# Will this change to a Trainium2 kernel pass its check?

The kernel runs 3 model parts in a row (bertb, ebf, cerebras) on the 8 cores of one Trainium2 chip. It is written with Tile and Bass and kept as a source tree under src/, which a build step joins into one file. The check builds it, runs it in the instruction-level simulator with the race detector on, and compares the outputs with a reference. The source before the change passes.

## The change

~~~diff
--- a/src/bertb/attend.py
+++ b/src/bertb/attend.py
@@ -19,7 +19,7 @@
         nc.tensor.wait_ge(att["mx"], j - 1)
     for b in range(2):
         key = 640 * half + 320 * b
-        op = nc.tensor.matmul(banks[:, b, 0:320], k.t[f"q{head}"][0:64, q : q + m], k.t[f"k{head}"][0:64, key : key + 320], start=True, stop=True)
+        op = nc.tensor.matmul(banks[:, b, 0:320], k.t[f"q{head}"][:, q : q + m], k.t[f"k{head}"][:, key : key + 320], start=True, stop=True)
     op.then_inc(att["sc"], 1)
     nc.vector.wait_ge(att["sc"], j + 1)
     nc.vector.tensor_reduce(k.t["pm"][0:m, j % 8 : j % 8 + 1], banks[:, :, 0:320], AX.XY, ALU.max).then_inc(att["mx"], 1)
@@ -109,7 +109,8 @@
     nc, s = k.nc, k.s
     nc.tensor.wait_ge(s.act, n.act)
     nc.tensor.wait_ge(s.dve, n.dve)
-    nc.tensor.wait_ge(s.pool, n.pool)
+    nc.tensor.wait_ge(s.pool, 12)
+    nc.scalar.preload_act_table_set("natural_log_exp_and_others")
     nc.scalar.wait_ge(s.pe, n.pe)
     nc.vector.wait_ge(s.pe, n.pe)
     nc.vector.memset(k.t["mixa"][:, T:], 0.0)
@@ -140,6 +141,7 @@
 def windows_of_a(k, n):
     nc, s, t = k.nc, k.s, k.t
     nc.gpsimd.wait_ge(s.att["mv"], 3)
+    nc.gpsimd.wait_ge(s.pool, n.pool)
     send = t["send"][0:64]
     nc.gpsimd.tensor_copy(send[:, :, 0:64], t["mixa"][:, 0:SEG0].rearrange("p (r q) -> p r q", r=8)).then_inc(s.pool, 1)
     segs = windows(t["mixa"], SEG0 - 4, 40).rearrange("p (g r) q -> p g r q", g=3)
--- a/src/bertb/ffn.py
+++ b/src/bertb/ffn.py
@@ -12,6 +12,7 @@
     nc, s, t = k.nc, k.s, k.t
     wo = [k.u[f"bertb_wo{h}"] for h in range(2)]
     nc.tensor.wait_ge(s.first["own"], 64)
+    nc.tensor.wait_ge(s.first["rows0"], 32)
     nc.tensor.wait_ge(s.att["mx"], 2 * 16)
     for i in ORDER:
         m = TILES[i][1]
--- a/src/bertb/load.py
+++ b/src/bertb/load.py
@@ -1,23 +1,23 @@
 from concourse import bass
 from src.bertb.config import D, SEG0, SEGS, WIN
 from src.bertb.plan import B_DOWN, B_O
-from src.common import vec
-def rows_act(k):
+def first_act(k):
     nc, s, rows = k.nc, k.s, k.t["rows0"]
+    for i, name in enumerate(("bertb_w_q", "bertb_w_k", "bertb_w_v")):
+        nc.scalar.dma_start(out=k.t["wraw"][:, i], in_=k.ins[name][:, :].rearrange("(k p) n -> p k n", p=128)).then_inc(s.first["wqkv"], 16)
     for i, name in enumerate(("bertb_b_q", "bertb_b_k", "bertb_b_v")):
         nc.scalar.dma_start(out=rows[0:1, 192 * i : 192 * i + 192], in_=bass.AP(k.ins[name], 0, [[192, 1], [1, 192]])).then_inc(s.first["row"], 16)
-    for col, name in ((B_O, "bertb_b_o"), (B_DOWN, "bertb_b_down")):
-        nc.scalar.dma_start(out=rows[0:1, col : col + D], in_=bass.AP(k.ins[name], 0, [[D, 1], [1, D]])).then_inc(s.first["row"], 16)
-    vec.load(nc, s, k.ins, k.t["vec_rows"])
-    for i, name in enumerate(("bertb_g_m", "bertb_b_m")):
-        nc.scalar.dma_start(out=k.t["gm_bm"][:, i, :], in_=bass.AP(k.ins[name], 0, [[0, 120], [1, D]])).then_inc(s.first["bcast"], 16)
 def first_sync(k):
-    nc, s, x = k.nc, k.s, k.ins["bertb_x"]
-    for i, name in enumerate(("bertb_w_q", "bertb_w_k", "bertb_w_v")):
-        nc.sync.dma_start(out=k.t["wraw"][:, i], in_=k.ins[name][:, :].rearrange("(k p) n -> p k n", p=128)).then_inc(s.first["wqkv"], 16)
-    tiles = x[:, :].rearrange("(t p) d -> p t d", p=128)
+    nc, s = k.nc, k.s
+    tiles = k.ins["bertb_x"][:, :].rearrange("(t p) d -> p t d", p=128)
     for i in range(5):
         nc.sync.dma_start(out=k.t["xs"][:, 2 * i : 2 * i + 2, :], in_=tiles[:, 2 * i : 2 * i + 2, :]).then_inc(s.first[f"x{i}"], 16)
+def rows_sync(k):
+    nc, s = k.nc, k.s
+    for col, name in ((B_O, "bertb_b_o"), (B_DOWN, "bertb_b_down")):
+        nc.sync.dma_start(out=k.t["rows0"][0:1, col : col + D], in_=bass.AP(k.ins[name], 0, [[D, 1], [1, D]])).then_inc(s.first["rows0"], 16)
+    for i, name in enumerate(("bertb_g_m", "bertb_b_m")):
+        nc.sync.dma_start(out=k.t["gm_bm"][:, i, :], in_=bass.AP(k.ins[name], 0, [[0, 120], [1, D]])).then_inc(s.first["bcast"], 16)
 def own_sync(k, pid):
     nc, s, x, own, pad = k.nc, k.s, k.ins["bertb_x"], k.t["own"], k.dram["xpad"]
     last = SEG0 + 256 * (SEGS - 1) - 4
--- a/src/bertb/output.py
+++ b/src/bertb/output.py
@@ -8,7 +8,4 @@
         for g in range(3):
             row = 512 + 256 * g + 32 * rank
             to_rank0(out[row : row + 32, :], y0[40 * g + 4 : 40 * g + 36, 1, :], "out0")
-        if rank == 0:
-            k.nc.gpsimd.wait_ge(k.s.rx["out0"], SENDS * sum(exchange.engines(r) for r in range(8)))
-        k.nc.gpsimd.wait_ge(k.s.tx, exchange.ARRIVED + SENDS * exchange.engines(rank))
 
--- a/src/bertb/plan.py
+++ b/src/bertb/plan.py
@@ -10,11 +10,11 @@
         ("xT", [128, 6, PAD], BF16, 15360),
         ("wraw", [128, 3, 6, 192], BF16, 30816),
         ("wab", [128, 3, 6, 128], BF16, 37728),
-        ("ka", [65, T], BF16, 42336),
-        ("kb", [65, T], BF16, 44896),
-        ("qa", [65, T], BF16, 47456),
+        ("ka", [128, T], BF16, 42336),
+        ("kb", [128, T], BF16, 44896),
+        ("qa", [128, T], BF16, 47456),
         ("qbn", [64, PAD], BF16, 50016),
-        ("qb", [65, 8 * HALF], BF16, 52608),
+        ("qb", [128, 8 * HALF], BF16, 52608),
         ("vab", [128, 10, 2, 128], BF16, 54080),
         ("recv", [128, 8, LOC], BF16, 59200),
         ("rows0", [1, 2496], BF16, 62144),
--- a/src/bertb/project.py
+++ b/src/bertb/project.py
@@ -3,27 +3,35 @@
 from src.bertb.plan import AB, RAW
 from src.common.types import ACT, ALU
 CHUNKS = ((0, 512), (512, 512), (1024, 256))
-SELECT = 16
+SELECT = 12
+def frames(k, n):
+    nc, s, t = k.nc, k.s, k.t
+    nc.gpsimd.wait_ge(s.pool, n.pool)
+    for name in ("qa", "ka", "kb", "qb"):
+        nc.gpsimd.memset(t[name][64:128, :], 0.0).then_inc(s.pool, 1)
+    nc.gpsimd.wait_ge(s.pool, n.pool + 4)
+    for head in range(2):
+        nc.gpsimd.memset(t["vab"][:, :, head, HEAD:], 1.0).then_inc(s.pool, 1)
+    nc.gpsimd.wait_ge(s.pool, n.pool + 6)
+    for name in ("ka", "kb"):
+        nc.gpsimd.memset(t[name][64:65, :], 1.0).then_inc(s.pool, 1)
+    return n._replace(pool=n.pool + 8)
 def select(k, n):
     nc, s, t = k.nc, k.s, k.t
     h, not_h = 0, 1
-    nc.vector.memset(t["ka"][64:65, :], 1.0).then_inc(s.dve, 1)
-    nc.vector.memset(t["kb"][64:65, :], 1.0).then_inc(s.dve, 1)
-    for head in range(2):
-        nc.vector.memset(t["vab"][:, :, head, HEAD:], 1.0).then_inc(s.dve, 1)
     raw = t["rows0"][0:1, RAW:AB].rearrange("p (i c) -> p i c", i=3)
     ab = t["rows0"][0:1, AB : AB + 384].rearrange("p (i c) -> p i c", i=3)
     par = t["par"]
     pairs = [(t["wab"][:, i], t["wraw"][:, i], 128) for i in range(3)] + [(ab, raw, 1)]
     nc.vector.wait_ge(s.dve, n.dve)
     nc.vector.wait_ge(s.first["wqkv"], 48)
-    nc.vector.wait_ge(s.first["row"], 80)
+    nc.vector.wait_ge(s.first["row"], 48)
     for out, src, p in pairs:
         nc.vector.tensor_scalar(out[:, :, 0:64], src[:, :, 0:64], par[0:p, not_h : not_h + 1], None, ALU.mult).then_inc(s.dve, 1)
     for out, src, p in pairs:
         nc.vector.tensor_copy(out[:, :, 64:128], src[:, :, 64:128]).then_inc(s.dve, 1)
     for i, (out, src, p) in enumerate(pairs):
-        nc.vector.wait_ge(s.dve, n.dve + 5 + i)
+        nc.vector.wait_ge(s.dve, n.dve + 1 + i)
         nc.vector.scalar_tensor_tensor(out[:, :, 0:64], src[:, :, 128:192], par[0:p, h : h + 1], out[:, :, 0:64], ALU.mult, ALU.add).then_inc(s.dve, 1)
     return n._replace(dve=n.dve + SELECT)
 def transposes(k, n, lo, hi):
@@ -47,7 +55,7 @@
 def groups_before(i):
     return i + 3 * (i // 4)
 def evacs(i):
-    return i // 2 + 1 + 3 * (i // 4)
+    return i // 2 + 1 + 3 * (i // 4) + (SELECT if i % 2 == 0 and i >= 4 else 0)
 def chunk(k, n, c):
     nc, s, t = k.nc, k.s, k.t
     lo, size = CHUNKS[c]
@@ -57,14 +65,14 @@
         g = 3 * c + j
         bank = 4 + g % 4
         pe = n.pe + done + g + 1
-        before = n._replace(act=n.act + done // 2 + g, dve=n.dve + done // 2 + g)
+        before = n._replace(act=n.act + done // 2 + g, dve=n.dve + SELECT + done // 2 + g)
         if j == 0:
             nc.tensor.wait_ge(s.act, before.act)
             nc.tensor.wait_ge(s.dve, before.dve)
         elif g >= 4:
             was = n.act + min(4 * ((g - 4) // 3) + 4, 10) // 2 + g - 3
             nc.tensor.wait_ge(s.act, was)
-            nc.tensor.wait_ge(s.dve, was - n.act + n.dve)
+            nc.tensor.wait_ge(s.dve, was - n.act + n.dve + SELECT)
         if j < 2:
             w = 1 - j
             ps = k.arena.bank(bank, 128, size)
@@ -94,11 +102,12 @@
             nc.scalar.copy(out[64:128], v[64:128]).then_inc(s.act, 1)
 def emit(k, n):
     k.nc.tensor.wait_ge(k.s.pool, 4)
-    k.nc.tensor.wait_ge(k.s.dve, n.dve)
     for c in range(3):
         transposes(k, n, 4 * c, min(4 * c + 4, 10))
+        if c == 0:
+            select(k, n._replace(dve=n.dve + 2))
         chunk(k, n, c)
-    return n._replace(pe=n.pe + 19, act=n.act + 14, dve=n.dve + 14)
+    return n._replace(pe=n.pe + 19, act=n.act + 14, dve=n.dve + 14 + SELECT)
 def half_of_b(k, n):
     nc, s, par = k.nc, k.s, k.t["par"]
     nc.vector.memset(k.t["qbn"][:, T:], 0.0).then_inc(s.dve, 1)
--- a/src/cerebras/output.py
+++ b/src/cerebras/output.py
@@ -1,13 +1,10 @@
 from src.cerebras.config import COLS
 from src.common import exchange
 SENDS = 2
-def send(k, n, sent):
+def send(k, n):
     k.nc.gpsimd.wait_ge(k.s.dve, n.dve)
     k.nc.gpsimd.wait_ge(k.s.act, n.act)
     for rank, to_rank0 in exchange.arms(k):
         for i in range(2):
             to_rank0(k.dram["y2"][128 * i : 128 * i + 128, COLS * rank : COLS * rank + COLS], k.t["y2"][:, i, :], "out2")
-        if rank == 0:
-            k.nc.gpsimd.wait_ge(k.s.rx["out2"], SENDS * sum(exchange.engines(r) for r in range(8)))
-        k.nc.gpsimd.wait_ge(k.s.tx, sent(rank) + SENDS * exchange.engines(rank))
 
--- a/src/cerebras/plan.py
+++ b/src/cerebras/plan.py
@@ -24,7 +24,7 @@
             ("qb_raw", [128, T], BF16, 12448),
             ("qb2", [128, 128], BF16, 12960),
             ("vc", [128, 2, T], BF16, 13216),
-            ("mask", [128, 3, T], BF16, 74048),
+            ("mask", [128, 3, T], BF16, 28320),
             ("prob2", [128, 3, T], BF16, 14240),
             ("prob2T", [128, 3, 2, 128], BF16, 15776),
             ("mix_own", [128, 384], BF16, 17312),
--- a/src/common/consts.py
+++ b/src/common/consts.py
@@ -17,8 +17,9 @@
             ("stat", [128, 32], F32, 3968),
         ],
     )
+def load_id(nc, s, t):
+    nc.sync.dma_start(out=t["pid"][:], in_=bass.AP(nc.partition_id_tensor, 0, [[0, 128], [1, 1]])).then_inc(s.first["pid"], 16)
 def emit(nc, s, n, t):
-    nc.sync.dma_start(out=t["pid"][:], in_=bass.AP(nc.partition_id_tensor, 0, [[0, 128], [1, 1]])).then_inc(s.first["pid"], 16)
     nc.vector.memset(t["vec_rows"][:], 0.0).then_inc(s.dve, 1)
     nc.vector.memset(t["ones"][:], 1.0).then_inc(s.dve, 1)
     nc.vector.memset(t["par"][:, 4:5], -0.5).then_inc(s.dve, 1)
--- a/src/common/exchange.py
+++ b/src/common/exchange.py
@@ -16,6 +16,13 @@
                 out_ap=out, in_ap=in_, remote_sem=k.s.rx[sem], local_sem=k.s.tx, pid=to.pnc, routing_id=to.rid, dma_engine_mask=mask
             )
         yield rank, send
+def finish(k, broadcasts, sends):
+    for arm in k.nc.gpsimd.switch_core_id(n=128):
+        rank = arm.logical % N_CORE
+        if rank == 0:
+            for sem, count in sends:
+                k.nc.gpsimd.wait_ge(k.s.rx[sem], count * sum(engines(r) for r in range(N_CORE)))
+        k.nc.gpsimd.wait_ge(k.s.tx, ARRIVED * broadcasts + engines(rank) * sum(count for _, count in sends))
 def engines(rank):
     return 16 if rank < 4 else 8
 
--- a/src/common/sems.py
+++ b/src/common/sems.py
@@ -12,7 +12,7 @@
     tx: object
 ATT = ("sc", "mx", "nm", "rw", "rc", "st", "ex", "av", "mv")
 RX = ("mix0", "key0", "key1", "val0", "val1", "hand", "mix2", "row2", "stat2", "sum2", "out0", "out1", "out2", "seg2")
-FIRST = ("pid", "wqkv", "x0", "x1", "x2", "x3", "x4", "vec", "row", "xpad", "own", "bcast", "pbpad", "row1", "row2", "vec2", "xs2", "ebf_bias0", "ebf_bias1")
+FIRST = ("pid", "wqkv", "x0", "x1", "x2", "x3", "x4", "vec", "row", "rows0", "xpad", "own", "bcast", "pbpad", "row1", "row2", "vec2", "xs2", "ebf_bias0", "ebf_bias1")
 def alloc(tc):
     new = tc.alloc_semaphore
     return Sems(
--- a/src/common/vec.py
+++ b/src/common/vec.py
@@ -16,11 +16,11 @@
         c += n
     raise KeyError(name)
 def load(nc, s, ins, rows):
-    nc.scalar.wait_ge(s.dve, 1)
+    nc.sync.wait_ge(s.dve, 1)
     for name, n in COLUMNS:
         if name and name not in BY_CORE:
             c = column(name)
-            nc.scalar.dma_start(out=rows[c % 128 : c % 128 + n, c // 128, :], in_=bass.AP(ins[name], 0, [[128, n], [1, 128]])).then_inc(
+            nc.sync.dma_start(out=rows[c % 128 : c % 128 + n, c // 128, :], in_=bass.AP(ins[name], 0, [[128, n], [1, 128]])).then_inc(
                 s.first["vec"], 16
             )
 def transpose(nc, s, n, arena, rows, ident, vec, bank):
--- a/src/ebf/gate.py
+++ b/src/ebf/gate.py
@@ -4,13 +4,13 @@
 from src.common.vec import column
 from src.ebf.config import CH, EPS, LOC
 ORDER = tuple(range(12, 24)) + tuple(range(12))
-SUM_AT, SQ_AT = 18, 24
+SUM_AT = 18
 def up(k, n):
     nc, s, t = k.nc, k.s, k.t
     bias = cols(t["vec"], column("ebf_b_in"), 24)
     for i, h in enumerate(ORDER):
         if i == SUM_AT:
-            sum_channels(k, n, t["uT"], 4, n.act + 12)
+            sum_channels(k, n)
             center(k, n)
         w = k.u[f"ebf_in{h // 6}"]
         if h % 6 == 0:
@@ -25,15 +25,12 @@
         nc.scalar.wait_ge(s.pe, n.pe + i + 1 + (i >= SUM_AT))
         dst = t["uT"][:, h - 12, :] if h >= 12 else t["aT"][:, h, :]
         nc.scalar.activation(out=dst, in_=ps, func=ACT.Gelu_apprx_tanh, bias=bias[h]).then_inc(s.act, 1)
-    nc.tensor.wait_ge(s.dve, n.dve + 3)
-    sum_channels(k, n, t["sq"], 5, 0)
     scale(k, n)
-    return n._replace(pe=n.pe + 26, act=n.act + 24, dve=n.dve + 19, pool=n.pool + 1)
-def sum_channels(k, n, x, bank, act):
-    if act:
-        k.nc.tensor.wait_ge(k.s.act, act)
+    return n._replace(pe=n.pe + 27, act=n.act + 24, dve=n.dve + 20, pool=n.pool + 1)
+def sum_channels(k, n):
+    k.nc.tensor.wait_ge(k.s.act, n.act + 12)
     ones = k.t["ones"][:, 0:128]
-    accumulate(k.nc, k.arena.bank(bank, 128, LOC), [(ones, x[:, c, :]) for c in range(12)]).then_inc(k.s.pe, 1)
+    accumulate(k.nc, k.arena.bank(4, 128, LOC), [(ones, k.t["uT"][:, c, :]) for c in range(12)]).then_inc(k.s.pe, 1)
 def everywhere(stat):
     return stat.unsqueeze(1).broadcast_to([128, 12, LOC])
 def center(k, n):
@@ -46,17 +43,25 @@
     nc.vector.tensor_tensor(t["sq"][:], t["cT"][:], t["cT"][:], ALU.mult).then_inc(s.dve, 1)
 def scale(k, n):
     nc, s, t = k.nc, k.s, k.t
+    nc.tensor.wait_ge(s.dve, n.dve + 3)
+    var = k.arena.bank(5, LOC, 1)
+    accumulate(nc, var, [(t["sq"][:, c, :], t["ones"][:, 0:1]) for c in range(12)]).then_inc(s.pe, 1)
     nc.vector.wait_ge(s.pe, n.pe + 26)
-    nc.vector.tensor_scalar(t["mean_g"][:], k.arena.bank(5, 128, LOC), 1.0 / CH, EPS, ALU.mult, ALU.add).then_inc(s.dve, 1)
+    nc.vector.tensor_scalar(t["var_g"][:, 0:1], var, 1.0 / CH, EPS, ALU.mult, ALU.add).then_inc(s.dve, 1)
     nc.gpsimd.wait_ge(s.dve, n.dve + 4)
-    nc.gpsimd.tensor_tensor(t["rstd_g"][:], t["mean_g"][:], t["par"][:, 4:5].broadcast_to([128, LOC]), ALU.pow).then_inc(s.pool, 1)
+    nc.gpsimd.tensor_tensor(t["var_g"][:, 1:2], t["var_g"][:, 0:1], t["par"][0:LOC, 4:5], ALU.pow).then_inc(s.pool, 1)
     nc.vector.wait_ge(s.pool, n.pool + 1)
-    nc.vector.tensor_tensor(t["cT"][:], t["cT"][:], everywhere(t["rstd_g"][:]), ALU.mult).then_inc(s.dve, 1)
+    nc.vector.tensor_scalar(t["diag_g"][:], t["ident"][0:LOC, 0:LOC], t["var_g"][:, 1:2], None, ALU.mult).then_inc(s.dve, 1)
+    nc.tensor.wait_ge(s.dve, n.dve + 5)
+    rstd = k.arena.bank(4, 128, LOC)
+    accumulate(nc, rstd, [(t["ones_f"][0:LOC, :], t["diag_g"][:])]).then_inc(s.pe, 1)
+    nc.vector.wait_ge(s.pe, n.pe + 27)
+    nc.vector.tensor_tensor(t["cT"][:], t["cT"][:], everywhere(rstd), ALU.mult).then_inc(s.dve, 1)
     gain, bias = cols(t["vec"], column("ebf_g_s"), 12), cols(t["vec"], column("ebf_b_s"), 12)
-    nc.vector.wait_ge(s.dve, n.dve + 5)
+    nc.vector.wait_ge(s.dve, n.dve + 6)
     for c in range(12):
         nc.vector.tensor_scalar(t["uT"][:, c, :], t["cT"][:, c, :], gain[c], bias[c], ALU.mult, ALU.add).then_inc(s.dve, 1)
-    nc.vector.wait_ge(s.dve, n.dve + 17)
+    nc.vector.wait_ge(s.dve, n.dve + 18)
     for side, edge in ((2, slice(0, 4)), (3, slice(LOC - 4, LOC))):
         nc.vector.tensor_scalar(t["uT"][:, :, edge], t["uT"][:, :, edge], t["par"][:, side : side + 1], None, ALU.mult).then_inc(s.dve, 1)
 
--- a/src/ebf/output.py
+++ b/src/ebf/output.py
@@ -1,13 +1,10 @@
 from src.common import exchange
 SENDS = 3
-def send(k, n, sent):
+def send(k, n):
     k.nc.gpsimd.wait_ge(k.s.dve, n.dve)
     k.nc.gpsimd.wait_ge(k.s.act, n.act)
     for rank, to_rank0 in exchange.arms(k):
         for g in range(3):
             row = 256 * g + 32 * rank
             to_rank0(k.dram["y1"][row : row + 32, :], k.t["y1"][32 * g : 32 * g + 32, :], "out1")
-        if rank == 0:
-            k.nc.gpsimd.wait_ge(k.s.rx["out1"], SENDS * sum(exchange.engines(r) for r in range(8)))
-        k.nc.gpsimd.wait_ge(k.s.tx, sent(rank) + SENDS * exchange.engines(rank))
 
--- a/src/ebf/plan.py
+++ b/src/ebf/plan.py
@@ -9,7 +9,7 @@
 PE_VALUES = PE_KEYS + 6
 PE_QUERIES = PE_VALUES + 2
 PE_GATE = PE_QUERIES + 6
-PE_CONV = PE_GATE + 26
+PE_CONV = PE_GATE + 27
 PE_GATE_OUT = PE_CONV + 3
 PE_ATTEND = PE_GATE_OUT + 6
 PE_PROJECT = PE_ATTEND + 2
@@ -34,10 +34,12 @@
             ("cT", [128, 12, LOC], BF16, 15392),
             ("sq", [128, 12, LOC], BF16, 18272),
             ("mean_g", [128, LOC], F32, 21152),
-            ("rstd_g", [128, LOC], F32, 21632),
+            ("var_g", [LOC, 2], F32, 21632),
+            ("diag_g", [LOC, LOC], F32, 27840),
             ("gated", [128, 12, MID], BF16, 22112),
             ("pairT", [128, 12, MID], BF16, 24576),
-            ("mT", [128, 12, OWN], BF16, 27040),
+            ("mT", [128, 12, OWN], BF16, 15392),
+            ("ones_f", [128, 128], F32, 27328),
             ("prob", [128, 2, D], BF16, 29344),
             ("probT", [128, 2, 6, 128], BF16, 32416),
             ("key_all", [128, 8, 6, OWN], BF16, 35648),
@@ -48,15 +50,15 @@
             ("key_own", [128, 6, OWN], BF16, 58496),
             ("value_own", [OWN, D], BF16, 59648),
             ("qT", [128, 6, LOC], BF16, 61184),
-            ("x2", [OWN, D], BF16, 62624),
-            ("xhat2", [OWN, D], BF16, 64160),
-            ("h2T", [128, 6, OWN], BF16, 65696),
-            ("hid1T", [128, 12, OWN], BF16, 66848),
-            ("y1", [OWN, D], BF16, 69152),
-            ("hand_all", [128, 8, 6, 32], BF16, 70688),
-            ("max_sum", [LOC, 24], F32, 73760),
-            ("sel", [LOC, OWN], BF16, 73856),
-            ("ha_own", [128, 6, OWN], BF16, 66848),
+            ("x2", [OWN, D], BF16, 62720),
+            ("xhat2", [OWN, D], BF16, 64256),
+            ("h2T", [128, 6, OWN], BF16, 65792),
+            ("hid1T", [128, 12, OWN], BF16, 66944),
+            ("y1", [OWN, D], BF16, 61184),
+            ("hand_all", [128, 8, 6, 32], BF16, 69248),
+            ("max_sum", [LOC, 24], F32, 27232),
+            ("sel", [LOC, OWN], BF16, 27040),
+            ("ha_own", [128, 6, OWN], BF16, 66944),
             ("xhat3", [32, D], BF16, 54080),
             ("hand_own", [128, 6, 32], BF16, 58496),
         ],
--- a/src/ebf/taps.py
+++ b/src/ebf/taps.py
@@ -3,6 +3,7 @@
 from src.ebf.config import LOC, own
 def gate(k, n):
     k.nc.gpsimd.wait_ge(k.s.dve, n.dve)
+    k.nc.gpsimd.wait_ge(k.s.pool, n.pool)
     diagonals(k, "dg7", column("ebf_taps"), 7)
     return n._replace(pool=n.pool + 12)
 def merge(k, n):
@@ -12,8 +13,9 @@
     diagonals(k, "dg3", column("ebf_merge_taps"), 3)
     return n._replace(pool=n.pool + 13)
 def select(k, n):
+    k.nc.gpsimd.memset(k.t["ones_f"][:], 1.0).then_inc(k.s.pool, 1)
     k.nc.gpsimd.tensor_copy(k.t["sel"][:].rearrange("p (g q) -> p g q", g=3), own(k.t["ident"][0:LOC, 0:LOC])).then_inc(k.s.pool, 1)
-    return n._replace(pool=n.pool + 1)
+    return n._replace(pool=n.pool + 2)
 def diagonals(k, out, first, taps):
     t, shape = k.t, [128, taps, 128]
     for c in range(12):
--- a/src/schedule.py
+++ b/src/schedule.py
@@ -36,15 +36,17 @@
 def bertb(k, pid):
     nc, s, t = k.nc, k.s, k.t
     n = Counts()
+    consts.load_id(nc, s, t)
+    load.first_act(k)
     load.first_sync(k)
     n = consts.emit(nc, s, n, t)
-    load.rows_act(k)
+    load.rows_sync(k)
     load.own_sync(k, pid)
-    nc.sync.wait_ge(s.dve, 1)
+    vec.load(nc, s, k.ins, t["vec_rows"])
     cer_load.columns(k, pid)
     ebf_load.position_bias(k)
     stream.load(nc, s, [u for u in k.u.values() if u.after <= bertb_plan.PE_OUT])
-    n = project.select(k, n)
+    n = project.frames(k, n)
     n = project.emit(k, n)
     n = project.half_of_b(k, n)
     n = vec.transpose(nc, s, n, k.arena, t["vec_rows"], t["ident"], t["vec"], 0)
@@ -64,14 +66,14 @@
     ffn.up(k, n)
     n = ffn.down(k, before_up)
     n = ffn.norm_m(k, n)
-    output.send(k, n)
+    n = taps.select(k, n)
     return n
 def ebf(k, n, pid):
     n = norm_in.emit(k, n)
-    n = taps.select(k, n)
     n = ebf_project.keys(k, n)
     n = ebf_project.values(k, n)
     ebf_project.send(k, n)
+    output.send(k, n)
     n = ebf_project.queries(k, n)
     n = gate.up(k, n)
     n = conv.taps(k, n)
@@ -86,11 +88,11 @@
     before_up = n
     mlp.up(k, n)
     n = mlp.down(k, before_up)
-    sent = lambda rank: exchange.ARRIVED * 5 + output.SENDS * exchange.engines(rank)
-    ebf_output.send(k, n, sent)
+    n = hand.emit(k, n)
+    ebf_output.send(k, n)
+    return n
+def cerebras(k, n, pid):
     n = cer_load.masks(k, n)
-    return hand.emit(k, n)
-def cerebras(k, n, pid):
     cer_load.residual(k, pid)
     n = cer_project.gains(k, n)
     n = cer_project.emit(k, n)
@@ -100,8 +102,8 @@
     n = cer_mlp.up(k, n)
     n = cer_mlp.down(k, n)
     n = cer_mlp.total(k, n)
-    sent = lambda rank: exchange.ARRIVED * 11 + (output.SENDS + ebf_output.SENDS) * exchange.engines(rank)
-    cer_output.send(k, n, sent)
+    cer_output.send(k, n)
+    exchange.finish(k, 11, (("out0", output.SENDS), ("out1", ebf_output.SENDS), ("out2", cer_output.SENDS)))
 def store(tc, outs, dram):
     nc = tc.nc
     with tc.If(nc.partition_id() == 0):
~~~

## Review

The change touches semaphores, memory offsets, engine orders and the ending waits across three phases. Where does src/ebf/plan.py place each tile?

~~~text
$ cat -n src/ebf/plan.py | sed -n '1,80p'
1	from concourse import bass
2	from src.bertb import plan as before
3	from src.common import arena as A
4	from src.common.stream import Unit, by_chunks
5	from src.common.types import BF16, F32
6	from src.ebf.config import D, LOC, MID, OWN
7	PE_NORM = before.PE_END
8	PE_KEYS = PE_NORM + 2
9	PE_VALUES = PE_KEYS + 6
10	PE_QUERIES = PE_VALUES + 2
11	PE_GATE = PE_QUERIES + 6
12	PE_CONV = PE_GATE + 26
13	PE_GATE_OUT = PE_CONV + 3
14	PE_ATTEND = PE_GATE_OUT + 6
15	PE_PROJECT = PE_ATTEND + 2
16	PE_MERGE = PE_PROJECT + 8
17	PE_NORM_M = PE_MERGE + 4
18	PE_UP = PE_NORM_M + 2
19	PE_DOWN = PE_UP + 12
20	PE_HAND = PE_DOWN + 1
21	PE_END = PE_HAND + 1
22	B_V, B_MERGE, B_DOWN = 0, 768, 1536
23	PB = 1552
24	def tensors(arena):
25	    diagonals = A.table(arena, A.DIAG, A.WORK, [("dg7", [128, 12, 7, 128], BF16, 0), ("dg3", [128, 12, 3, 128], BF16, 21504)])
26	    return diagonals | A.table(
27	        arena, A.WORK, A.END,
28	        [
29	            ("rows1", [1, 2304], BF16, 0),
30	            ("mixn", [128, D], BF16, 4608),
31	            ("mixT1", [128, 6, LOC], BF16, 6144),
32	            ("aT", [128, 12, LOC], BF16, 9632),
33	            ("uT", [128, 12, LOC], BF16, 12512),
34	            ("cT", [128, 12, LOC], BF16, 15392),
35	            ("sq", [128, 12, LOC], BF16, 18272),
36	            ("mean_g", [128, LOC], F32, 21152),
37	            ("rstd_g", [128, LOC], F32, 21632),
38	            ("gated", [128, 12, MID], BF16, 22112),
39	            ("pairT", [128, 12, MID], BF16, 24576),
40	            ("mT", [128, 12, OWN], BF16, 27040),
41	            ("prob", [128, 2, D], BF16, 29344),
42	            ("probT", [128, 2, 6, 128], BF16, 32416),
43	            ("key_all", [128, 8, 6, OWN], BF16, 35648),
44	            ("value_all", [128, 6, D], BF16, 44864),
45	            ("xhat", [LOC, D], BF16, 54080),
46	            ("haT", [128, 6, LOC], BF16, 55616),
47	            ("hgT", [128, 6, LOC], BF16, 57056),
48	            ("key_own", [128, 6, OWN], BF16, 58496),
49	            ("value_own", [OWN, D], BF16, 59648),
50	            ("qT", [128, 6, LOC], BF16, 61184),
51	            ("x2", [OWN, D], BF16, 62624),
52	            ("xhat2", [OWN, D], BF16, 64160),
53	            ("h2T", [128, 6, OWN], BF16, 65696),
54	            ("hid1T", [128, 12, OWN], BF16, 66848),
55	            ("y1", [OWN, D], BF16, 69152),
56	            ("hand_all", [128, 8, 6, 32], BF16, 70688),
57	            ("max_sum", [LOC, 24], F32, 73760),
58	            ("sel", [LOC, OWN], BF16, 73856),
59	            ("ha_own", [128, 6, OWN], BF16, 66848),
60	            ("xhat3", [32, D], BF16, 54080),
61	            ("hand_own", [128, 6, 32], BF16, 58496),
62	        ],
63	    )
64	def units(ins, pbpad, pid):
65	    w = lambda name, c0, c1: ins[f"ebf_w_{name}"][:, c0:c1].rearrange("(k p) n -> p k n", p=128)
66	    rows = lambda name, r0, r1: ins[f"ebf_w_{name}"][r0:r1, :].rearrange("(k p) n -> p k n", p=128)
67	    out = [
68	        Unit("ebf_k", [128, 6, D], by_chunks(w("k", 0, D), 3), PE_VALUES),
69	        Unit("ebf_v", [128, 6, D], by_chunks(w("v", 0, D), 3), PE_QUERIES),
70	        Unit("ebf_q", [128, 6, D], by_chunks(w("q", 0, D), 3), PE_GATE),
71	    ]
72	    for b, done in ((2, 6), (3, 12), (0, 18), (1, 25)):
73	        out.append(Unit(f"ebf_in{b}", [128, 6, D], by_chunks(w("in", D * b, D * b + D), 3), PE_GATE + done))
74	    for b in range(2):
75	        out.append(Unit(f"ebf_out{b}", [128, 6, D], by_chunks(rows("out", D * b, D * b + D), 3), PE_ATTEND))
76	    for b in range(2):
77	        window = lambda q: bass.AP(pbpad, pid * -32 + (736 - 256 * (2 - q) + 6 * b * PB), [[1, 40], [PB, 6], [1, D]])
78	        parts = [(slice(40 * q, 40 * q + 40), window(q)) for q in range(3)]
79	        out.append(Unit(f"ebf_bias{b}", [LOC, 6, D], parts[0:2], PE_ATTEND + b + 1, parts[2]))
80	    out.append(Unit("ebf_o", [128, 6, D], by_chunks(w("o", 0, D), 3), PE_MERGE))
~~~

The plan places several tiles on shared offsets. Where over the whole of src/ are the sends, scatters, rx waits and tx waits?

~~~text
$ grep -rnE 'exchange\.|s\.rx|s\.tx|remote_sem|ARRIVED' src
src/ebf/output.py:6:    for rank, to_rank0 in exchange.arms(k):
src/ebf/output.py:11:            k.nc.gpsimd.wait_ge(k.s.rx["out1"], SENDS * sum(exchange.engines(r) for r in range(8)))
src/ebf/output.py:12:        k.nc.gpsimd.wait_ge(k.s.tx, sent(rank) + SENDS * exchange.engines(rank))
src/ebf/hand.py:9:    exchange.gather(k, k.dram["y1_all"][:, :], x, "seg2", "R p f -> S (R p) f")
src/ebf/hand.py:22:    exchange.gather(k, t["hand_all"][:].rearrange("p r c q -> p r (c q)"), t["hand_own"][:].rearrange("p c q -> p (c q)"), "hand", "R p f -> S p R f")
src/ebf/project.py:51:        exchange.gather(k, to, mine, f"key{i}", "R p f -> S p R f")
src/ebf/project.py:56:        exchange.gather(k, t["value_all"][:, :, part], t["value_own"][:, part], f"val{i}", "R (g i) f -> S (R i) g f", g=6)
src/ebf/attend.py:22:        nc.tensor.wait_ge(s.rx[f"key{h // 6}"], 16)
src/ebf/attend.py:53:        nc.tensor.wait_ge(s.rx[f"val{h // 6}"], 16)
src/schedule.py:56:    exchange.scatter(k, t["recv"][:], t["send"][:].rearrange("p r q -> p (r q)"), "mix0", "R p (S f) -> S p R f")
src/schedule.py:89:    sent = lambda rank: exchange.ARRIVED * 5 + output.SENDS * exchange.engines(rank)
src/schedule.py:103:    sent = lambda rank: exchange.ARRIVED * 11 + (output.SENDS + ebf_output.SENDS) * exchange.engines(rank)
src/common/exchange.py:3:ARRIVED = 16
src/common/exchange.py:5:    k.nc.gpsimd.remote_dma_broadcast_einops(out, in_, remote_sem=k.s.rx[sem], local_sem=k.s.tx, rearrange=pattern)
src/common/exchange.py:7:    k.nc.gpsimd.remote_dma_broadcast_einops(out, in_, remote_sem=k.s.rx[sem], local_sem=k.s.tx, repeat=pattern, sizes=sizes or None)
src/common/exchange.py:16:                out_ap=out, in_ap=in_, remote_sem=k.s.rx[sem], local_sem=k.s.tx, pid=to.pnc, routing_id=to.rid, dma_engine_mask=mask
src/cerebras/output.py:7:    for rank, to_rank0 in exchange.arms(k):
src/cerebras/output.py:11:            k.nc.gpsimd.wait_ge(k.s.rx["out2"], SENDS * sum(exchange.engines(r) for r in range(8)))
src/cerebras/output.py:12:        k.nc.gpsimd.wait_ge(k.s.tx, sent(rank) + SENDS * exchange.engines(rank))
src/cerebras/mlp.py:11:    nc.vector.wait_ge(s.rx["stat2"], 16)
src/cerebras/mlp.py:16:    nc.vector.wait_ge(s.rx["row2"], 16)
src/cerebras/mlp.py:75:    exchange.scatter(k, t["sum_all"][:].rearrange("p r (i c) -> p r i c", i=2), t["part"][:], "sum2", "R p i (S c) -> S p R i c")
src/cerebras/mlp.py:85:    nc.tensor.wait_ge(s.rx["sum2"], 16)
src/cerebras/project.py:10:    nc.vector.wait_ge(s.rx["hand"], 16)
src/cerebras/project.py:11:    nc.scalar.wait_ge(s.rx["hand"], 16)
src/cerebras/attend.py:37:    exchange.gather(k, t["mix_all"][:], t["mix_own"][:], "mix2", "R p f -> S p R f")
src/cerebras/load.py:32:    k.nc.sync.wait_ge(k.s.rx["seg2"], 16)
src/cerebras/out.py:13:    nc.tensor.wait_ge(s.rx["mix2"], 16)
src/cerebras/out.py:24:    exchange.gather(k, t["stat_all"][:].rearrange("p r i c -> p r (i c)"), t["stat_own"][:].rearrange("p i c -> p (i c)"), "stat2", "R p f -> S p R f")
src/cerebras/out.py:26:    exchange.gather(k, t["row_all"][:].rearrange("p r i c -> p r (i c)"), t["row_own"][:].rearrange("p i c -> p (i c)"), "row2", "R p f -> S p R f")
src/bertb/output.py:6:    for rank, to_rank0 in exchange.arms(k):
src/bertb/output.py:12:            k.nc.gpsimd.wait_ge(k.s.rx["out0"], SENDS * sum(exchange.engines(r) for r in range(8)))
src/bertb/output.py:13:        k.nc.gpsimd.wait_ge(k.s.tx, exchange.ARRIVED + SENDS * exchange.engines(rank))
src/bertb/ffn.py:24:    nc.tensor.wait_ge(s.rx["mix0"], 16)
~~~

The plan left open how the projection orders select against transposes and chunks. Which counts of Act, DVE and PE does src/bertb/project.py wait on before the change?

~~~text
$ cat -n src/bertb/project.py | sed -n '1,80p'
1	from concourse import bass
2	from src.bertb.config import HEAD, SEG0, T
3	from src.bertb.plan import AB, RAW
4	from src.common.types import ACT, ALU
5	CHUNKS = ((0, 512), (512, 512), (1024, 256))
6	SELECT = 16
7	def select(k, n):
8	    nc, s, t = k.nc, k.s, k.t
9	    h, not_h = 0, 1
10	    nc.vector.memset(t["ka"][64:65, :], 1.0).then_inc(s.dve, 1)
11	    nc.vector.memset(t["kb"][64:65, :], 1.0).then_inc(s.dve, 1)
12	    for head in range(2):
13	        nc.vector.memset(t["vab"][:, :, head, HEAD:], 1.0).then_inc(s.dve, 1)
14	    raw = t["rows0"][0:1, RAW:AB].rearrange("p (i c) -> p i c", i=3)
15	    ab = t["rows0"][0:1, AB : AB + 384].rearrange("p (i c) -> p i c", i=3)
16	    par = t["par"]
17	    pairs = [(t["wab"][:, i], t["wraw"][:, i], 128) for i in range(3)] + [(ab, raw, 1)]
18	    nc.vector.wait_ge(s.dve, n.dve)
19	    nc.vector.wait_ge(s.first["wqkv"], 48)
20	    nc.vector.wait_ge(s.first["row"], 80)
21	    for out, src, p in pairs:
22	        nc.vector.tensor_scalar(out[:, :, 0:64], src[:, :, 0:64], par[0:p, not_h : not_h + 1], None, ALU.mult).then_inc(s.dve, 1)
23	    for out, src, p in pairs:
24	        nc.vector.tensor_copy(out[:, :, 64:128], src[:, :, 64:128]).then_inc(s.dve, 1)
25	    for i, (out, src, p) in enumerate(pairs):
26	        nc.vector.wait_ge(s.dve, n.dve + 5 + i)
27	        nc.vector.scalar_tensor_tensor(out[:, :, 0:64], src[:, :, 128:192], par[0:p, h : h + 1], out[:, :, 0:64], ALU.mult, ALU.add).then_inc(s.dve, 1)
28	    return n._replace(dve=n.dve + SELECT)
29	def transposes(k, n, lo, hi):
30	    nc, s, t = k.nc, k.s, k.t
31	    for i in range(lo, hi):
32	        bank = i % 4
33	        nc.tensor.wait_ge(s.first[f"x{i // 2}"], 16)
34	        if i >= 4:
35	            nc.tensor.wait_ge(s.act if i % 2 else s.dve, (n.act if i % 2 else n.dve) + evacs(i - 4))
36	        for c in range(6):
37	            op = nc.tensor.transpose(k.arena.bank16(bank, 128, 128, 128 * c), t["xs"][:, i, 128 * c : 128 * c + 128], t["ident"][:])
38	        op.then_inc(s.pe, 1)
39	        src = k.arena.bank16(bank, 128, 768).rearrange("p (c q) -> p c q", c=6)
40	        dst = t["xT"][:, :, 128 * i : 128 * i + 128]
41	        if i % 2:
42	            nc.scalar.wait_ge(s.pe, n.pe + groups_before(i) + 1)
43	            nc.scalar.copy(dst, src).then_inc(s.act, 1)
44	        else:
45	            nc.vector.wait_ge(s.pe, n.pe + groups_before(i) + 1)
46	            nc.vector.tensor_copy(dst, src).then_inc(s.dve, 1)
47	def groups_before(i):
48	    return i + 3 * (i // 4)
49	def evacs(i):
50	    return i // 2 + 1 + 3 * (i // 4)
51	def chunk(k, n, c):
52	    nc, s, t = k.nc, k.s, k.t
53	    lo, size = CHUNKS[c]
54	    tiles = size // 128
55	    done = min(4 * c + 4, 10)
56	    for j in range(3):
57	        g = 3 * c + j
58	        bank = 4 + g % 4
59	        pe = n.pe + done + g + 1
60	        before = n._replace(act=n.act + done // 2 + g, dve=n.dve + done // 2 + g)
61	        if j == 0:
62	            nc.tensor.wait_ge(s.act, before.act)
63	            nc.tensor.wait_ge(s.dve, before.dve)
64	        elif g >= 4:
65	            was = n.act + min(4 * ((g - 4) // 3) + 4, 10) // 2 + g - 3
66	            nc.tensor.wait_ge(s.act, was)
67	            nc.tensor.wait_ge(s.dve, was - n.act + n.dve)
68	        if j < 2:
69	            w = 1 - j
70	            ps = k.arena.bank(bank, 128, size)
71	            for c6 in range(6):
72	                nc.tensor.matmul(ps, t["wab"][:, w, c6, :], t["xT"][:, c6, lo : lo + size], start=c6 == 0, stop=False)
73	            nc.tensor.matmul(ps, t["rows0"][0:1, AB + 128 * w : AB + 128 * w + 128], t["ones"][0:1, 0:size], start=False, stop=True).then_inc(s.pe, 1)
74	        else:
75	            for i in range(tiles):
76	                ps = k.arena.bank(bank, 128, 128, 128 * i)
77	                for c6 in range(6):
78	                    nc.tensor.matmul(ps, t["xT"][:, c6, lo + 128 * i : lo + 128 * i + 128], t["wab"][:, 2, c6, :], start=c6 == 0, stop=False)
79	                op = nc.tensor.matmul(ps, t["ones"][0:1, 0:128], t["rows0"][0:1, AB + 256 : AB + 384], start=False, stop=True)
80	            op.then_inc(s.pe, 1)
~~~

The printed lines showed the tx waits in the three output files as the grep's complete list of tx waits, all removed before finish; hand_own and key_own share offset 58496. What orders the hand_own write in src/ebf/hand.py after the key_own gather, which reads until tx counts it?

~~~text
$ cat -n src/ebf/hand.py | sed -n '1,23p'
1	from src.common import exchange, norm
2	from src.common.mm import halves
3	from src.ebf.config import EPS
4	def emit(k, n):
5	    nc, s, t = k.nc, k.s, k.t
6	    m, x = 32, t["y1"][0:32, :]
7	    nc.gpsimd.wait_ge(s.dve, n.dve)
8	    nc.gpsimd.wait_ge(s.act, n.act)
9	    exchange.gather(k, k.dram["y1_all"][:, :], x, "seg2", "R p f -> S (R p) f")
10	    nc.vector.wait_ge(s.dve, n.dve)
11	    nc.vector.wait_ge(s.act, n.act)
12	    norm.stats(nc, s, n.dve, n.pool, halves(x), t["stat"], m, 0, EPS, t["par"])
13	    nc.scalar.wait_ge(s.pool, n.pool + 3)
14	    norm.normalize(nc, s, t["xhat3"][:], x, t["stat"], m, 0)
15	    nc.tensor.wait_ge(s.act, n.act + 1)
16	    for c in range(6):
17	        op = nc.tensor.transpose(k.arena.bank16(0, 128, m, m * c), t["xhat3"][:, 128 * c : 128 * c + 128], t["ident"][0:m, 0:m])
18	    op.then_inc(s.pe, 1)
19	    nc.vector.wait_ge(s.pe, n.pe + 1)
20	    nc.vector.tensor_copy(t["hand_own"][:].rearrange("p c q -> p (c q)"), k.arena.bank16(0, 128, 6 * m)).then_inc(s.dve, 1)
21	    nc.gpsimd.wait_ge(s.dve, n.dve + 4)
22	    exchange.gather(k, t["hand_all"][:].rearrange("p r c q -> p r (c q)"), t["hand_own"][:].rearrange("p c q -> p (c q)"), "hand", "R p f -> S p R f")
23	    return n._replace(dve=n.dve + 4, pool=n.pool + 3, act=n.act + 1, pe=n.pe + 1)
~~~

The projection's counts are 2 evacuations, 12 select steps and one per group before the matmul waits. Which rows of qa, qb, ka and kb are read and written in src/bertb/attend.py, and under which waits?

~~~text
$ cat -n src/bertb/attend.py | sed -n '1,80p'
1	from src.bertb.config import SEG0, T
2	from src.bertb.project import windows
3	from src.common.types import ACT, ALU, AX
4	CHUNKS = (("a", 0, 256), ("a", 256, 512), ("a", 768, 512), ("b", 256, 480), ("b", 0, 256))
5	N_KEY = T // 128
6	N_UNIT = sum(-(-q // 128) for _, _, q in CHUNKS)
7	RING = 4
8	def units(c):
9	    _, q0, nq = CHUNKS[c]
10	    return [(q0 + u, min(128, nq - u)) for u in range(0, nq, 128)]
11	def unit0(c):
12	    return sum(len(units(i)) for i in range(c))
13	def score(k, c, u, half):
14	    nc, att = k.nc, k.s.att
15	    head, (q, m) = CHUNKS[c][0], units(c)[u]
16	    j = 2 * (unit0(c) + u) + half
17	    banks = k.arena.bank(2 * (j % 2), m, 1024).rearrange("p (b x) -> p b x", b=2)
18	    if j >= 2:
19	        nc.tensor.wait_ge(att["mx"], j - 1)
20	    for b in range(2):
21	        key = 640 * half + 320 * b
22	        op = nc.tensor.matmul(banks[:, b, 0:320], k.t[f"q{head}"][0:64, q : q + m], k.t[f"k{head}"][0:64, key : key + 320], start=True, stop=True)
23	    op.then_inc(att["sc"], 1)
24	    nc.vector.wait_ge(att["sc"], j + 1)
25	    nc.vector.tensor_reduce(k.t["pm"][0:m, j % 8 : j % 8 + 1], banks[:, :, 0:320], AX.XY, ALU.max).then_inc(att["mx"], 1)
26	def negate(k, c, u):
27	    nc, att = k.nc, k.s.att
28	    m, g = units(c)[u][1], unit0(c) + u
29	    nc.vector.wait_ge(att["mx"], 2 * g + 2)
30	    if g >= 4:
31	        nc.vector.wait_ge(att["rw"], g - 3)
32	    nc.vector.tensor_reduce(k.t["nm"][0:m, g % 4 : g % 4 + 1], k.t["pm"][0:m, 2 * g % 8 : 2 * g % 8 + 2], AX.X, ALU.max, negate=True).then_inc(att["nm"], 1)
33	def turn(k, c, u):
34	    nc, att = k.nc, k.s.att
35	    m, g = units(c)[u][1], unit0(c) + u
36	    nc.tensor.wait_ge(att["nm"], g + 1)
37	    if u == 0:
38	        nc.tensor.wait_ge(att["rc"], c)
39	    row = k.arena.bank(6, 1, m, 128 * u, row0=64)
40	    nc.tensor.matmul(row, k.t["nm"][0:m, g % 4 : g % 4 + 1], k.t["ident"][0:m, 0:m], start=True, stop=True).then_inc(att["rw"], 1)
41	def row_copy(k, c):
42	    head, q0, nq = CHUNKS[c]
43	    k.nc.scalar.wait_ge(k.s.att["rw"], unit0(c + 1))
44	    k.nc.scalar.copy(k.t[f"q{head}"][64:65, q0 : q0 + nq], k.arena.bank(6, 1, nq, row0=64)).then_inc(k.s.att["rc"], 1)
45	def turned(k, c, i):
46	    nc, att = k.nc, k.s.att
47	    head, q0, nq = CHUNKS[c]
48	    e = N_KEY * c + i
49	    if i == 0:
50	        nc.tensor.wait_ge(att["rc"], c + 1)
51	    if e >= 2:
52	        nc.tensor.wait_ge(att["ex"], e - 1)
53	    nc.tensor.matmul(
54	        k.arena.bank(4 + e % 2, 128, nq), k.t[f"k{head}"][:, 128 * i : 128 * i + 128], k.t[f"q{head}"][:, q0 : q0 + nq], start=True, stop=True
55	    ).then_inc(att["st"], 1)
56	def exponential(k, c, i):
57	    nc, att = k.nc, k.s.att
58	    nq, e = CHUNKS[c][2], N_KEY * c + i
59	    nc.scalar.wait_ge(att["st"], e + 1)
60	    if e >= RING:
61	        nc.scalar.wait_ge(att["av"], e - RING + 1)
62	    nc.scalar.activation(out=k.t["pt"][:, e % RING, 0:nq], in_=k.arena.bank(4 + e % 2, 128, nq), func=ACT.Exp).then_inc(att["ex"], 1)
63	def product(k, c, i):
64	    nc, att = k.nc, k.s.att
65	    head, _, nq = CHUNKS[c]
66	    e = N_KEY * c + i
67	    nc.tensor.wait_ge(att["ex"], e + 1)
68	    if i == 0:
69	        nc.tensor.wait_ge(att["mv"], c)
70	    nc.tensor.matmul(
71	        k.arena.bank(7, 128, nq), k.t["vab"][:, i, "ab".index(head), :], k.t["pt"][:, e % RING, 0:nq], start=i == 0, stop=i == N_KEY - 1
72	    ).then_inc(att["av"], 1)
73	def inverse(k, n, c):
74	    nc, s, att, t = k.nc, k.s, k.s.att, k.t
75	    nq = CHUNKS[c][2]
76	    nc.scalar.wait_ge(att["av"], N_KEY * (c + 1))
77	    if c:
78	        nc.scalar.wait_ge(att["mv"], c)
79	    nc.scalar.activation(out=t["rinv"][:, 0:nq], in_=k.arena.bank(7, 64, nq, row0=64), func=ACT.Ln).then_inc(s.act, 1)
80	    nc.scalar.wait_ge(s.act, n.act + 2 * c + 1)
~~~

The printed grep gave the gathers of key0, key1, val0 and val1 in src/ebf/project.py at lines 51 and 56. Which waits surround these gathers, and who writes key_own and value_own?

~~~text
$ cat -n src/ebf/project.py | sed -n '1,69p'
1	from src.common import exchange, stream
2	from src.common.mm import accumulate, cols, pair
3	from src.common.types import ACT, ALU
4	from src.common.vec import column
5	from src.ebf.config import D, LOC, OWN, own
6	from src.ebf.plan import B_V
7	def keys(k, n):
8	    nc, s, t = k.nc, k.s, k.t
9	    w = k.u["ebf_k"]
10	    stream.arrived(nc.tensor, s, w)
11	    nc.tensor.wait_ge(s.dve, n.dve - 3)
12	    nc.tensor.wait_ge(s.act, n.act - 3)
13	    bias = cols(t["vec"], column("ebf_b_k"), 6)
14	    for m in range(6):
15	        if m >= 2:
16	            nc.tensor.wait_ge(s.act if m % 2 else s.dve, (n.act if m % 2 else n.dve) + m // 2)
17	        ps = k.arena.bank(2 + m % 2, 128, LOC)
18	        accumulate(nc, ps, [(w.tensor[:, c, 128 * m : 128 * m + 128], t["haT"][:, c, :]) for c in range(6)]).then_inc(s.pe, 1)
19	        dst = t["key_own"][:, m, :].rearrange("p (g q) -> p g q", g=3)
20	        if m % 2:
21	            nc.scalar.wait_ge(s.pe, n.pe + m + 1)
22	            nc.scalar.activation(out=dst, in_=own(ps), func=ACT.Identity, bias=bias[m]).then_inc(s.act, 1)
23	        else:
24	            nc.vector.wait_ge(s.pe, n.pe + m + 1)
25	            nc.vector.tensor_scalar(dst, own(ps), bias[m], None, ALU.add).then_inc(s.dve, 1)
26	    return n._replace(pe=n.pe + 6, dve=n.dve + 3, act=n.act + 3)
27	def values(k, n):
28	    nc, s, t = k.nc, k.s, k.t
29	    w = k.u["ebf_v"]
30	    stream.arrived(nc.tensor, s, w)
31	    nc.tensor.wait_ge(s.first["row1"], 48)
32	    nc.vector.tensor_copy(t["ha_own"][:].rearrange("p c (g q) -> p c g q", g=3), t["haT"][:].rearrange("p c (g q) -> p c g q", g=3)[:, :, :, 4:36]).then_inc(s.dve, 1)
33	    nc.tensor.wait_ge(s.dve, n.dve + 1)
34	    for b in range(2):
35	        ps = pair(k.arena, 4, OWN)[:, b]
36	        part = slice(384 * b, 384 * b + 384)
37	        accumulate(nc, ps, [(t["ones"][0:1, 0:OWN], t["rows1"][0:1, B_V + 384 * b : B_V + 384 * b + 384])], stop=False)
38	        accumulate(nc, ps, [(t["ha_own"][:, c, :], w.tensor[:, c, part]) for c in range(6)], start=False).then_inc(s.pe, 1)
39	    nc.vector.wait_ge(s.pe, n.pe + 1)
40	    nc.vector.tensor_copy(t["value_own"][:, 0:384], pair(k.arena, 4, OWN)[:, 0]).then_inc(s.dve, 1)
41	    nc.scalar.wait_ge(s.pe, n.pe + 2)
42	    nc.scalar.copy(t["value_own"][:, 384:], pair(k.arena, 4, OWN)[:, 1]).then_inc(s.act, 1)
43	    return n._replace(pe=n.pe + 2, dve=n.dve + 2, act=n.act + 1)
44	def send(k, n):
45	    nc, s, t = k.nc, k.s, k.t
46	    for i in range(2):
47	        nc.gpsimd.wait_ge(s.dve, n.dve - 3 + i)
48	        nc.gpsimd.wait_ge(s.act, n.act - 3 + 2 * i)
49	        part = slice(3 * i, 3 * i + 3)
50	        to, mine = t["key_all"][:, :, part].rearrange("p r m q -> p r (m q)"), t["key_own"][:, part].rearrange("p m q -> p (m q)")
51	        exchange.gather(k, to, mine, f"key{i}", "R p f -> S p R f")
52	    nc.gpsimd.wait_ge(s.dve, n.dve)
53	    nc.gpsimd.wait_ge(s.act, n.act)
54	    for i in range(2):
55	        part = slice(384 * i, 384 * i + 384)
56	        exchange.gather(k, t["value_all"][:, :, part], t["value_own"][:, part], f"val{i}", "R (g i) f -> S (R i) g f", g=6)
57	def queries(k, n):
58	    nc, s, t = k.nc, k.s, k.t
59	    w = k.u["ebf_q"]
60	    stream.arrived(nc.tensor, s, w)
61	    bias = cols(t["vec"], column("ebf_b_q"), 6)
62	    for m in range(6):
63	        if m >= 2:
64	            nc.tensor.wait_ge(s.dve, n.dve + m - 1)
65	        ps = k.arena.bank(6 + m % 2, 128, LOC)
66	        accumulate(nc, ps, [(w.tensor[:, c, 128 * m : 128 * m + 128], t["haT"][:, c, :]) for c in range(6)]).then_inc(s.pe, 1)
67	        nc.vector.wait_ge(s.pe, n.pe + m + 1)
68	        nc.vector.tensor_scalar(t["qT"][:, m, :], ps, bias[m], 0.125, ALU.add, ALU.mult).then_inc(s.dve, 1)
69	    return n._replace(pe=n.pe + 6, dve=n.dve + 6)
~~~

hand.py line 20 writes hand_own on nc.vector after waits on dve, act, pool and pe; none of its lines wait for tx, and project.py lines 46 to 56 showed key_own read by gathers. The question of when a send has read its source stays open. Where does lib/concourse explain local_sem, and the end of the source read?

~~~text
$ grep -rnE '(local_sem|source).*(read|sent|complete|done|finish|overwrit|reus)|in_ap.*(reus|overwrit)' lib/concourse
(library or docs, not printed)
~~~

Which banks and which waits does src/ebf/gate.py use in lines 1 to 61, around sums, center and scale?

~~~text
$ cat -n src/ebf/gate.py | sed -n '1,61p'
1	from src.common import stream
2	from src.common.mm import accumulate, cols
3	from src.common.types import ACT, ALU
4	from src.common.vec import column
5	from src.ebf.config import CH, EPS, LOC
6	ORDER = tuple(range(12, 24)) + tuple(range(12))
7	SUM_AT, SQ_AT = 18, 24
8	def up(k, n):
9	    nc, s, t = k.nc, k.s, k.t
10	    bias = cols(t["vec"], column("ebf_b_in"), 24)
11	    for i, h in enumerate(ORDER):
12	        if i == SUM_AT:
13	            sum_channels(k, n, t["uT"], 4, n.act + 12)
14	            center(k, n)
15	        w = k.u[f"ebf_in{h // 6}"]
16	        if h % 6 == 0:
17	            stream.arrived(nc.tensor, s, w)
18	        if i >= 4:
19	            nc.tensor.wait_ge(s.act, n.act + i - 3)
20	        else:
21	            nc.tensor.wait_ge(s.dve, n.dve)
22	            nc.tensor.wait_ge(s.act, n.act)
23	        ps = k.arena.bank(i % 4, 128, LOC)
24	        accumulate(nc, ps, [(w.tensor[:, c, 128 * (h % 6) : 128 * (h % 6) + 128], t["hgT"][:, c, :]) for c in range(6)]).then_inc(s.pe, 1)
25	        nc.scalar.wait_ge(s.pe, n.pe + i + 1 + (i >= SUM_AT))
26	        dst = t["uT"][:, h - 12, :] if h >= 12 else t["aT"][:, h, :]
27	        nc.scalar.activation(out=dst, in_=ps, func=ACT.Gelu_apprx_tanh, bias=bias[h]).then_inc(s.act, 1)
28	    nc.tensor.wait_ge(s.dve, n.dve + 3)
29	    sum_channels(k, n, t["sq"], 5, 0)
30	    scale(k, n)
31	    return n._replace(pe=n.pe + 26, act=n.act + 24, dve=n.dve + 19, pool=n.pool + 1)
32	def sum_channels(k, n, x, bank, act):
33	    if act:
34	        k.nc.tensor.wait_ge(k.s.act, act)
35	    ones = k.t["ones"][:, 0:128]
36	    accumulate(k.nc, k.arena.bank(bank, 128, LOC), [(ones, x[:, c, :]) for c in range(12)]).then_inc(k.s.pe, 1)
37	def everywhere(stat):
38	    return stat.unsqueeze(1).broadcast_to([128, 12, LOC])
39	def center(k, n):
40	    nc, s, t = k.nc, k.s, k.t
41	    nc.vector.wait_ge(s.pe, n.pe + SUM_AT + 1)
42	    nc.vector.tensor_scalar(t["mean_g"][:], k.arena.bank(4, 128, LOC), 1.0 / CH, None, ALU.mult).then_inc(s.dve, 1)
43	    nc.vector.wait_ge(s.dve, n.dve + 1)
44	    nc.vector.tensor_tensor(t["cT"][:], t["uT"][:], everywhere(t["mean_g"][:]), ALU.subtract).then_inc(s.dve, 1)
45	    nc.vector.wait_ge(s.dve, n.dve + 2)
46	    nc.vector.tensor_tensor(t["sq"][:], t["cT"][:], t["cT"][:], ALU.mult).then_inc(s.dve, 1)
47	def scale(k, n):
48	    nc, s, t = k.nc, k.s, k.t
49	    nc.vector.wait_ge(s.pe, n.pe + 26)
50	    nc.vector.tensor_scalar(t["mean_g"][:], k.arena.bank(5, 128, LOC), 1.0 / CH, EPS, ALU.mult, ALU.add).then_inc(s.dve, 1)
51	    nc.gpsimd.wait_ge(s.dve, n.dve + 4)
52	    nc.gpsimd.tensor_tensor(t["rstd_g"][:], t["mean_g"][:], t["par"][:, 4:5].broadcast_to([128, LOC]), ALU.pow).then_inc(s.pool, 1)
53	    nc.vector.wait_ge(s.pool, n.pool + 1)
54	    nc.vector.tensor_tensor(t["cT"][:], t["cT"][:], everywhere(t["rstd_g"][:]), ALU.mult).then_inc(s.dve, 1)
55	    gain, bias = cols(t["vec"], column("ebf_g_s"), 12), cols(t["vec"], column("ebf_b_s"), 12)
56	    nc.vector.wait_ge(s.dve, n.dve + 5)
57	    for c in range(12):
58	        nc.vector.tensor_scalar(t["uT"][:, c, :], t["cT"][:, c, :], gain[c], bias[c], ALU.mult, ALU.add).then_inc(s.dve, 1)
59	    nc.vector.wait_ge(s.dve, n.dve + 17)
60	    for side, edge in ((2, slice(0, 4)), (3, slice(LOC - 4, LOC))):
61	        nc.vector.tensor_scalar(t["uT"][:, :, edge], t["uT"][:, :, edge], t["par"][:, side : side + 1], None, ALU.mult).then_inc(s.dve, 1)
~~~

gate.py lines 9 to 61 showed the two channel sums waited for at PE 19 and 26; the change leaves 19, keeps 26 for var and adds 27 for rstd, with DVE 4, 5 and 6 matching. hand.py line 12 calls norm.stats, whose pool step decides whether hand_own waits behind the gpsimd queue. What does src/common/norm.py lines 1 to 23 wait on and increment, and which engine does the power?

~~~text
$ cat -n src/common/norm.py | sed -n '1,23p'
1	from src.common.types import ACT, ALU
2	MEAN, VAR, RSTD, SHIFT = 12, 13, 14, 15
3	REGION = 16
4	def stats(nc, s, dve, pool, x, stat, m, base, eps, par, shift=True):
5	    st = stat[0:m, base : base + 12].rearrange("p (a b) -> p a b", a=2)
6	    for i in range(2):
7	        nc.vector.bn_stats(out=st[:, i, :], in_=x[:, i, :]).then_inc(s.dve, 1)
8	    nc.vector.wait_ge(s.dve, dve + 2)
9	    nc.vector.bn_aggr(out=stat[0:m, base + MEAN : base + VAR + 1], in_=st).then_inc(s.dve, 1)
10	    rstd(nc, s, dve + 3, pool, stat, m, base, eps, par)
11	    if shift:
12	        col = lambda c: stat[0:m, base + c : base + c + 1]
13	        nc.gpsimd.wait_ge(s.pool, pool + 2)
14	        nc.gpsimd.tensor_scalar(col(SHIFT), col(MEAN), col(RSTD), -1.0, ALU.mult, ALU.mult).then_inc(s.pool, 1)
15	def rstd(nc, s, dve, pool, stat, m, base, eps, par):
16	    col = lambda c: stat[0:m, base + c : base + c + 1]
17	    nc.gpsimd.wait_ge(s.dve, dve)
18	    nc.gpsimd.tensor_scalar(col(VAR), col(VAR), eps, None, ALU.add).then_inc(s.pool, 1)
19	    nc.gpsimd.wait_ge(s.pool, pool + 1)
20	    nc.gpsimd.tensor_tensor(col(RSTD), col(VAR), par[0:m, 4:5], ALU.pow).then_inc(s.pool, 1)
21	def normalize(nc, s, out, x, stat, m, base):
22	    col = lambda c: stat[0:m, base + c : base + c + 1]
23	    nc.scalar.activation(out=out, in_=x, func=ACT.Identity, bias=col(SHIFT), scale=col(RSTD)).then_inc(s.act, 1)
~~~

norm.py lines 17 to 20 put the power on gpsimd, so the old tx wait ahead of hand.emit held back hand_own. Do further waits on row, rows0, bcast or vec need the old count of 80?

~~~text
$ grep -rnE 'first\["(row|rows0|bcast|vec|own|wqkv|pid)"\]|first\[f' src
src/common/consts.py:21:    nc.sync.dma_start(out=t["pid"][:], in_=bass.AP(nc.partition_id_tensor, 0, [[0, 128], [1, 1]])).then_inc(s.first["pid"], 16)
src/common/consts.py:33:    nc.vector.wait_ge(s.first["pid"], 16)
src/common/vec.py:24:                s.first["vec"], 16
src/common/vec.py:27:    nc.tensor.wait_ge(s.first["vec"], 16 * N_DMA)
src/bertb/project.py:19:    nc.vector.wait_ge(s.first["wqkv"], 48)
src/bertb/project.py:20:    nc.vector.wait_ge(s.first["row"], 80)
src/bertb/project.py:33:        nc.tensor.wait_ge(s.first[f"x{i // 2}"], 16)
src/bertb/ffn.py:14:    nc.tensor.wait_ge(s.first["own"], 64)
src/bertb/ffn.py:100:    nc.vector.wait_ge(s.first["bcast"], 32)
src/bertb/load.py:8:        nc.scalar.dma_start(out=rows[0:1, 192 * i : 192 * i + 192], in_=bass.AP(k.ins[name], 0, [[192, 1], [1, 192]])).then_inc(s.first["row"], 16)
src/bertb/load.py:10:        nc.scalar.dma_start(out=rows[0:1, col : col + D], in_=bass.AP(k.ins[name], 0, [[D, 1], [1, D]])).then_inc(s.first["row"], 16)
src/bertb/load.py:13:        nc.scalar.dma_start(out=k.t["gm_bm"][:, i, :], in_=bass.AP(k.ins[name], 0, [[0, 120], [1, D]])).then_inc(s.first["bcast"], 16)
src/bertb/load.py:17:        nc.sync.dma_start(out=k.t["wraw"][:, i], in_=k.ins[name][:, :].rearrange("(k p) n -> p k n", p=128)).then_inc(s.first["wqkv"], 16)
src/bertb/load.py:20:        nc.sync.dma_start(out=k.t["xs"][:, 2 * i : 2 * i + 2, :], in_=tiles[:, 2 * i : 2 * i + 2, :]).then_inc(s.first[f"x{i}"], 16)
src/bertb/load.py:26:    nc.sync.dma_start(out=own[0:64, 0, :], in_=x[bass.ds(pid * 64, 64), :]).then_inc(s.first["own"], 16)
src/bertb/load.py:28:        nc.sync.dma_start(out=own[WIN * g : WIN * g + WIN, 1, :], in_=x[bass.ds(pid * 32 + (SEG0 + 256 * g - 4), WIN), :]).then_inc(s.first["own"], 16)
src/bertb/load.py:30:    nc.sync.dma_start(out=own[2 * WIN : 3 * WIN, 1, :], in_=pad[bass.ds(pid * 32, WIN), :]).then_inc(s.first["own"], 16)
~~~

What does tile.py at 628 to 690 say of when a send has read its source?

~~~text
$ cat -n lib/concourse/tile.py | sed -n '628,690p'
(library or docs, not printed)
~~~

tile.py lines 632 and 633 say of a collective's send that the slot given as local_sem keeps count, on the sending core, of finished DMAs, whose source reads are then over, and the first-semaphore grep showed the one row wait, in select, which the change lowers to 48. Does the run report the unordered pair of hand_own write and key_own broadcast read?

## Verdict

1. The change removes the tx waits of the three output files, the complete list by grep, and leaves one in finish after the last output send.
2. hand_own and key_own both start at 58496.
3. Before, ebf/output.py line 12 held gpsimd until tx counted 16*5 plus output sends; hand's power (norm.py line 20) came later on gpsimd, so hand_own waited behind the key reads.
4. Now hand.emit comes before the output send. Its waits are dve, act, pool and pe. The key0 arrival here covers what others sent here, not this core's sends to others; no return message was found before line 20. tile.py lines 632 and 633, on a collective's send, let the local_sem slot tell that the source reads are over.
5. Closed: project counts 2+12+3+1 = 18 for evacs(4); gate PE 26 and 27, DVE 4 to 20; row wait 48 (3 loads); row 64 of qa and qb stays zero in a chunk's columns until that chunk's row_copy, which waits rw.
6. Open: stream.py, conv.py, merge.py and the detector's treatment of broadcasts were not read. Step 4 weighs most: likely a data race.

Forecast: data race.

## The check

~~~text
tile_stack_bertb_ebf_cerebras.py: 41 modules, 1856 lines
E   concourse.bass_interp.WorkerRaceCondition: Worker process crashed during simulation: 1 (exit code 1), 2 (exit code 1), 3 (exit code 1), 4 (exit code 1), 5 (exit code 1), 6 (exit code 1), 7 (exit code 1), 8 (exit code 1)
E   Worker 1 raised bass_rust.RaceCondition: Single-core race (core 0)
E   WRITE(timed_kernel/hand_own_166) without proper synchronization with prior op READ(timed_kernel/key_own_153) that updates tx to 32, but this WRITE only waited on tx >= 0. The prior op reads the source of core 0's remote-DMA group 1: 8 of 8 directions arrived; core 0 semaphore 143: arrival value 2, this WRITE is ordered after 16; core 1 semaphore 143: arrival value 12, this WRITE is ordered after 0; core 7 semaphore 143: arrival value 12, this WRITE is ordered after 0; core 6 semaphore 143: arrival value 12, this WRITE is ordered after 0; core 2 semaphore 143: arrival value 12, this WRITE is ordered after 0; core 4 semaphore 143: arrival value 12, this WRITE is ordered after 0; core 3 semaphore 143: arrival value 14, this WRITE is ordered after 0; core 5 semaphore 143: arrival value 14, this WRITE is ordered after 0 (semaphore values counted in increments since the start of the program).
E   Prior Instruction I-2005 :  PL RemoteDMABroadcastHostgenTriggerAnt wait:S[act]>=64 out=[dt.bfloat16@timed_kernel/key_all_148_set:[[4608, 128], [576, 8], [1, 288]]] in=[dt.bfloat16@timed_kernel/key_own_153_set:[[576, 128], [1, 288]]] contiguous_bytes=576 remote_sem=143 remote_sem_name=rx_key0 local_sem_update=SyncUpdate(sync_type='semaphore', id=156, ant_name='tx', update_mode='sem-add-imm', update_value=16, update_reg=None) src_stride_d=0 src_stride_i=262144 src_stride_j=0 dst_stride_s=1152 dst_stride_i=262144 dst_stride_j=0 dim_i=128 dim_j=1 dst_shared=False cce=0 cce_dtype=0 replica_group_size=8 port_peer_only=False  layer=timed_kernel
E   Current Instruction I-3934 : DVE TensorCopy wait:S[pe]>=139 out=[dt.bfloat16@timed_kernel/hand_own_166_set:[[192, 128], [1, 192]]] in=[dt.bfloat16@psum_set:[[8192, 128], [1, 192]]]  update:S[dve]++1 layer=timed_kernel
E   Prior READ AP: PhysicalAccessPattern(ap=[[576, 128], [1, 288]], offset=0, dtype=dt.bfloat16, dynamic_ap_info=None, memref='timed_kernel/key_own_153', memsetref='timed_kernel/key_own_153_set', shape_register=None, bass_ap=None)
E   Current WRITE AP: PhysicalAccessPattern(ap=[[192, 128], [1, 192]], offset=0, dtype=dt.bfloat16, dynamic_ap_info=None, memref='timed_kernel/hand_own_166', memsetref='timed_kernel/hand_own_166_set', shape_register=None, bass_ap=None)
E   Shadow view of prior READ:1154
E   Shadow view of current WRITE:2234
E   Prior Instruction Traceback:
E     File "test_sim_stack_bertb_ebf_cerebras.py", line 1161, in test_tile_stack_bertb_ebf_cerebras
E       _rtest()
E     File "test_sim_stack_bertb_ebf_cerebras.py", line 867, in test_tile_stack_bertb_ebf_cerebras
E       _ret = tile_stack_bertb_ebf_cerebras_kernel(tc, ins, outs)
E     File "src/main.py:15, in tile_stack_bertb_ebf_cerebras_kernel
E       schedule__run(tc, ins, outs)
E     File "src/schedule.py:33, in schedule__run
E       n = schedule__ebf(k, n, pid)
E     File "src/schedule.py:75, in schedule__ebf
E       ebf_project__send(k, n)
E     File "src/ebf/project.py:51, in ebf_project__send
E       common_exchange__gather(k, to, mine, f"key{i}", "R p f -> S p R f")
E     File "src/common/exchange.py:7, in common_exchange__gather
E       k.nc.gpsimd.remote_dma_broadcast_einops(out, in_, remote_sem=k.s.rx[sem], local_sem=k.s.tx, repeat=pattern, sizes=sizes or None)
E     File "concourse/bass.py", line 830, in remote_dma_broadcast_einops
E   Current Instruction Traceback:
E     File "test_sim_stack_bertb_ebf_cerebras.py", line 1161, in test_tile_stack_bertb_ebf_cerebras
E       _rtest()
E     File "test_sim_stack_bertb_ebf_cerebras.py", line 867, in test_tile_stack_bertb_ebf_cerebras
E       _ret = tile_stack_bertb_ebf_cerebras_kernel(tc, ins, outs)
E     File "src/main.py:15, in tile_stack_bertb_ebf_cerebras_kernel
E       schedule__run(tc, ins, outs)
E     File "src/schedule.py:33, in schedule__run
E       n = schedule__ebf(k, n, pid)
E     File "src/schedule.py:91, in schedule__ebf
E       n = ebf_hand__emit(k, n)
E     File "src/ebf/hand.py:20, in ebf_hand__emit
E       nc.vector.tensor_copy(t["hand_own"][:].rearrange("p c q -> p (c q)"), k.arena.bank16(0, 128, 6 * m)).then_inc(s.dve, 1)
E   caused by RuntimeError: in instruction I-3934: OpDebugInfo(OpDebugInfoData { op_name: None, tensorizer_id: None, filename: Some("tile_stack_bertb_ebf_cerebras.py"), lineno: Some(1452), bass_funcname: Some("ebf_hand__emit"), kernel_name: Some("test_tile_stack_bertb_ebf_cerebras:timed_kernel"), 
E   (The other workers' errors are in this exception's `raised`, and on stderr.)
1 failed
~~~

## Finding the cause

The run names hand.py line 20 writing hand_own over the key0 source read of core 0, with 8 of 8 directions arrived and the write ordered after the key0 arrival on core 0 alone. A place at 72320 is under review. Does src/common/arena.py lines 1 to 33 give WORK and END space and allow that offset?

~~~text
$ cat -n src/common/arena.py | sed -n '1,33p'
1	from src.common.types import BF16, F32, U8
2	BASE = 16512
3	SLOT = 9216
4	N_SLOT = 11
5	CONST = BASE + N_SLOT * SLOT
6	CONST_BYTES = 4096
7	DIAG = CONST + CONST_BYTES
8	DIAG_BYTES = 30720
9	WORK = DIAG + DIAG_BYTES
10	END = 229344
11	BANK = 512
12	class Arena:
13	    def __init__(self, nc, stack):
14	        self.nc = nc
15	        stack.enter_context(nc.sbuf_tensor("slab", [128, END - BASE], U8))
16	        self.psum = nc.alloc_psum_tensor("psum", [128, 8 * BANK], F32)
17	        self.psum16 = self.psum[:].bitcast(BF16)
18	    def place(self, name, shape, dtype, offset):
19	        assert BASE <= offset and offset % 32 == 0, (name, offset)
20	        return self.nc.alloc_sbuf_tensor_at(name, shape, dtype, offset=offset)
21	    def bank(self, b, rows, cols, lo=0, row0=0):
22	        return self.psum[row0 : row0 + rows, b * BANK + lo : b * BANK + lo + cols]
23	    def bank16(self, b, rows, cols, lo=0):
24	        return self.psum16[0:rows, 2 * b * BANK + lo : 2 * b * BANK + lo + cols]
25	def table(arena, base, limit, rows):
26	    out = {}
27	    for name, shape, dtype, offset in rows:
28	        size = 4 if dtype == F32 else 2
29	        for n in shape[1:]:
30	            size *= n
31	        assert base + offset + size <= limit, (name, base + offset + size, limit)
32	        out[name] = arena.place(name, shape, dtype, base + offset)
33	    return out
~~~

Offset 72320 lies past hand_all (69248 + 8*6*32*2 = 72320) in the changed plan. gm_bm at 70208 also covers it. Where in src/bertb/ffn.py lines 60 to 113 is gm_bm last read, and on which engine?

~~~text
$ cat -n src/bertb/ffn.py | sed -n '60,114p'
60	    nc.tensor.wait_ge(s.act, n.act)
61	    for h in range(24):
62	        w = k.u[f"bertb_up{h // 6}"]
63	        if h % 6 == 0:
64	            stream.arrived(nc.tensor, s, w)
65	        if h >= 4:
66	            nc.tensor.wait_ge(s.act, n.act + h - 3)
67	        ps = k.arena.bank(h % 4, 128, LOC)
68	        for c in range(6):
69	            op = nc.tensor.matmul(ps, w.tensor[:, c, 128 * (h % 6) : 128 * (h % 6) + 128], t["x1T"][:, c, :], start=c == 0, stop=c == 5)
70	        op.then_inc(s.pe, 1)
71	        nc.scalar.wait_ge(s.pe, n.pe + h + 1)
72	        bias = t["vec"][:, column("bertb_b_up") + h : column("bertb_b_up") + h + 1]
73	        nc.scalar.activation(out=t["hidT"][:, h, :], in_=ps, func=ACT.Gelu_apprx_tanh, bias=bias).then_inc(s.act, 1)
74	    return n._replace(pe=n.pe + 24, act=n.act + 24)
75	def down(k, n):
76	    nc, s, t = k.nc, k.s, k.t
77	    for i in ORDER:
78	        first, m = TILES[i]
79	        for b in range(2):
80	            ps = pair(k, 4 + 2 * i, m)[:, b]
81	            nc.tensor.matmul(ps, t["ones"][0:1, 0:m], t["rows0"][0:1, B_DOWN + 384 * b : B_DOWN + 384 * b + 384], start=True, stop=False)
82	            for c in range(3):
83	                x1 = t["x1T"][:, 3 * b + c, first : first + m]
84	                nc.tensor.matmul(ps[:, 128 * c : 128 * c + 128], x1, t["ident"][:], start=False, stop=False)
85	    for h in range(24):
86	        w = k.u[f"bertb_down{h // 6}"]
87	        if h % 6 == 0:
88	            stream.arrived(nc.tensor, s, w)
89	        nc.tensor.wait_ge(s.act, n.act + h + 1)
90	        for i in ORDER:
91	            first, m = TILES[i]
92	            for b in range(2):
93	                op = nc.tensor.matmul(
94	                    pair(k, 4 + 2 * i, m)[:, b], t["hidT"][:, h, first : first + m], w.tensor[:, h % 6, 384 * b : 384 * b + 384], start=False, stop=h == 23
95	                )
96	            if h == 23 or (h % 6 == 5 and i == ORDER[1]):
97	                op.then_inc(s.pe, 1)
98	    return n._replace(pe=n.pe + 29, act=n.act + 24)
99	def norm_m(k, n):
100	    nc, s, t = k.nc, k.s, k.t
101	    nc.vector.wait_ge(s.first["bcast"], 32)
102	    for o, i in enumerate(ORDER):
103	        m = TILES[i][1]
104	        dve, pool = n.dve + 5 * o, n.pool + 2 * o
105	        col = lambda c: t["stat"][0:m, 16 * i + c : 16 * i + c + 1]
106	        ps, tmp = pair(k, 4 + 2 * i, m), t["tmp"][0:m, i, :]
107	        nc.vector.wait_ge(s.pe, n.pe - 1 + o)
108	        norm.stats(nc, s, dve, pool, ps, t["stat"], m, 16 * i, EPS, t["par"], shift=False)
109	        nc.vector.wait_ge(s.dve, dve + 3)
110	        nc.vector.scalar_tensor_tensor(halves(tmp), ps, col(norm.MEAN), halves(t["gm_bm"][0:m, 0, :]), ALU.subtract, ALU.mult).then_inc(s.dve, 1)
111	        nc.vector.wait_ge(s.dve, dve + 4)
112	        nc.vector.wait_ge(s.pool, pool + 2)
113	        nc.vector.scalar_tensor_tensor(t["y0"][0:m, i, :], tmp, col(norm.RSTD), t["gm_bm"][0:m, 1, :], ALU.mult, ALU.add).then_inc(s.dve, 1)
114	    return n._replace(dve=n.dve + 10, pool=n.pool + 4)
~~~

The cause is fixed by the message; the remaining point is who touches the new bytes. Which lines of src/ name gm_bm, hand_own, hand_all and own?

~~~text
$ grep -rnE 'gm_bm|hand_own|hand_all|"own"' src
src/ebf/hand.py:20:    nc.vector.tensor_copy(t["hand_own"][:].rearrange("p c q -> p (c q)"), k.arena.bank16(0, 128, 6 * m)).then_inc(s.dve, 1)
src/ebf/hand.py:22:    exchange.gather(k, t["hand_all"][:].rearrange("p r c q -> p r (c q)"), t["hand_own"][:].rearrange("p c q -> p (c q)"), "hand", "R p f -> S p R f")
src/ebf/plan.py:58:            ("hand_all", [128, 8, 6, 32], BF16, 69248),
src/ebf/plan.py:63:            ("hand_own", [128, 6, 32], BF16, 58496),
src/common/sems.py:15:FIRST = ("pid", "wqkv", "x0", "x1", "x2", "x3", "x4", "vec", "row", "rows0", "xpad", "own", "bcast", "pbpad", "row1", "row2", "vec2", "xs2", "ebf_bias0", "ebf_bias1")
src/cerebras/project.py:13:        src = t["hand_all"][:, :, c % 6, :]
src/bertb/plan.py:21:        ("own", [120, 2, D], BF16, 67136),
src/bertb/plan.py:22:        ("gm_bm", [120, 2, D], BF16, 70208),
src/bertb/ffn.py:14:    nc.tensor.wait_ge(s.first["own"], 64)
src/bertb/ffn.py:21:            nc.tensor.matmul(ps, t["ident"][0:m, 0:m], t["own"][0:m, i, 384 * b : 384 * b + 384], start=True, stop=False)
src/bertb/ffn.py:110:        nc.vector.scalar_tensor_tensor(halves(tmp), ps, col(norm.MEAN), halves(t["gm_bm"][0:m, 0, :]), ALU.subtract, ALU.mult).then_inc(s.dve, 1)
src/bertb/ffn.py:113:        nc.vector.scalar_tensor_tensor(t["y0"][0:m, i, :], tmp, col(norm.RSTD), t["gm_bm"][0:m, 1, :], ALU.mult, ALU.add).then_inc(s.dve, 1)
src/bertb/load.py:20:        nc.sync.dma_start(out=k.t["gm_bm"][:, i, :], in_=bass.AP(k.ins[name], 0, [[0, 120], [1, D]])).then_inc(s.first["bcast"], 16)
src/bertb/load.py:22:    nc, s, x, own, pad = k.nc, k.s, k.ins["bertb_x"], k.t["own"], k.dram["xpad"]
src/bertb/load.py:26:    nc.sync.dma_start(out=own[0:64, 0, :], in_=x[bass.ds(pid * 64, 64), :]).then_inc(s.first["own"], 16)
src/bertb/load.py:28:        nc.sync.dma_start(out=own[WIN * g : WIN * g + WIN, 1, :], in_=x[bass.ds(pid * 32 + (SEG0 + 256 * g - 4), WIN), :]).then_inc(s.first["own"], 16)
src/bertb/load.py:30:    nc.sync.dma_start(out=own[2 * WIN : 3 * WIN, 1, :], in_=pad[bass.ds(pid * 32, WIN), :]).then_inc(s.first["own"], 16)
~~~

Streamed weights could also lie near the new place. Where does src/common/stream.py lines 1 to 41 place the units, and does any lie inside WORK to END?

~~~text
$ cat -n src/common/stream.py | sed -n '1,41p'
1	from typing import NamedTuple
2	from src.common.arena import BASE, N_SLOT, SLOT
3	from src.common.sems import N_LOAD
4	from src.common.types import BF16
5	class Unit(NamedTuple):
6	    name: str
7	    shape: list
8	    halves: list
9	    done: int
10	    third: tuple = ()
11	def by_chunks(source, k):
12	    rows = slice(None)
13	    return [((rows, slice(0, k)), source[:, 0:k]), ((rows, slice(k, None)), source[:, k:])]
14	class Placed(NamedTuple):
15	    name: str
16	    tensor: object
17	    number: int
18	    halves: list
19	    after: int
20	    third: tuple
21	def place(arena, units):
22	    out = {}
23	    for u, unit in enumerate(units):
24	        assert len(unit.halves) == 2, unit.name
25	        t = arena.place(unit.name, unit.shape, BF16, BASE + u % N_SLOT * SLOT)
26	        out[unit.name] = Placed(unit.name, t, u, unit.halves, units[u - N_SLOT].done if u >= N_SLOT else 0, unit.third)
27	    return out
28	def load(nc, s, units):
29	    for p in units:
30	        if p.after:
31	            nc.sync.wait_ge(s.pe, p.after)
32	        if p.number >= N_LOAD:
33	            nc.sync.wait_ge(s.load[p.number % N_LOAD], 32 * (p.number // N_LOAD))
34	        for index, source in p.halves:
35	            nc.sync.dma_start(out=p.tensor[index], in_=source).then_inc(s.load[p.number % N_LOAD], 16)
36	        if p.third:
37	            nc.sync.dma_start(out=p.tensor[p.third[0]], in_=p.third[1]).then_inc(s.first[p.name], 16)
38	def arrived(engine, s, p):
39	    engine.wait_ge(s.load[p.number % N_LOAD], 32 * (p.number // N_LOAD + 1))
40	    if p.third:
41	        engine.wait_ge(s.first[p.name], 16)
~~~

stream.py line 25 puts units in slots below WORK, and arena.py gives WORK 16512+101376+4096+30720 = 152704 and END 229344, so 76640 bytes; ffn.py lines 110 and 113 read gm_bm on nc.vector long before hand.py line 20. Does moving hand_own to 72320 pass the check?

The message names the DVE write of hand_own (hand.py line 20, through schedule.py line 91) over the key0 broadcast's read of key_own (project.py line 51), both at offset 58496 of WORK. The read ends with tx at 32, and the write is ordered after tx 0; for key0 arrivals it is ordered after 16 on core 0 and after 0 on each other core. Before the change, ebf/output.py line 12 waited on gpsimd for tx at 16*5 plus output sends, and the power steps of hand.emit (norm.py lines 17 to 20) followed on that queue, so hand_own came after the key reads. Deleting that wait and placing ebf_output.send after hand.emit in schedule.py left the shared bytes unguarded.

~~~diff
--- a/src/ebf/plan.py
+++ b/src/ebf/plan.py
@@ -60,7 +60,7 @@
             ("sel", [LOC, OWN], BF16, 27040),
             ("ha_own", [128, 6, OWN], BF16, 66944),
             ("xhat3", [32, D], BF16, 54080),
-            ("hand_own", [128, 6, 32], BF16, 58496),
+            ("hand_own", [128, 6, 32], BF16, 72320),
         ],
     )
 def units(ins, pbpad, pid):
~~~

The check likely passes: hand_own takes 72320 to 72704, after hand_all and before y0 at 73568, where gm_bm is the earlier tile and its last reads are on nc.vector before norm_m ends. No wait is added, so the removed tx waits stay removed.

~~~text
tile_stack_bertb_ebf_cerebras.py: 41 modules, 1856 lines
Relative error of output 0 in the simulator: 3.541e-03
Relative error of output 1 in the simulator: 5.658e-03
Relative error of output 2 in the simulator: 6.309e-03
1 passed
~~~

## Why

In src/ebf/plan.py, hand_own and key_own both started at offset 58496. The key0 broadcast in src/ebf/project.py reads key_own and adds 16 to tx. Before the change, the gpsimd wait on tx in src/ebf/output.py stood ahead of the power step of hand.emit, on which the hand_own write depends through pool, act and pe. The change deleted that wait and moved the send behind hand.emit. The race detector reported hand_own's DVE write as ordered after tx >= 0, where the read brings tx to 32. With only hand_own moved, to 72320, the check passed. No run restored the wait or the order, so the runs do not separate these two edits.

With shared bytes, a tx wait ahead of hand.emit held and its absence raced; with hand_own clear of key_own, the version without that wait passed.

Read before the verdict: src/ebf/plan.py:1-80, src/bertb/project.py:1-80, src/ebf/hand.py:1-23, src/bertb/attend.py:1-80, src/ebf/project.py:1-69, src/ebf/gate.py:1-61, src/common/norm.py:1-23, lib/concourse/tile.py:628-690.
